# Will this change to a Trainium2 kernel pass its check?

The kernel runs 3 model parts in a row (wan, longf, mobilellm) on the 8 cores of one Trainium2 chip. It is written with Tile and Bass and kept as a source tree under src/, which a build step joins into one file. The check builds it, runs it in the instruction-level simulator with the race detector on, and compares the outputs with a reference. The source before the change passes.

## The change

~~~diff
--- a/src/schedule.py
+++ b/src/schedule.py
@@ -38,8 +38,6 @@
     consts.build(kit)
     begin(kit)
     norm.measure(kit)
-    norm.run(kit)
-    norm.rope_tables(kit)
     qkv.queries(kit)
     qkv.keys(kit)
     qkv.values(kit)
--- a/src/wan/norm.py
+++ b/src/wan/norm.py
@@ -45,51 +45,54 @@
             s.finish(dve, sb["x_half1"])
             s.finish(act, sb["ln_stat"], sb["eps6"])
             s.finish(s.pe, sb["heat"], kit.ps[1])
-def run(kit):
-    nc, sb = kit.nc, kit.sb
-    with section(kit, "wan norm turned") as s:
-        pe, dve, act = s.pe, s.dve, s.act
-        turned, emptied = {}, {}
-        def turn(b, k):
-            j = 12 * b + k
-            p = kit.bank16(j % 4)[:, 0:256]
-            if j >= 4:
-                pe.after(*emptied[j - 4])
-            for a in range(2):
-                last = nc.tensor.transpose(p[:, a * 128:(a + 1) * 128], tile(kit, 2 * b + a)[:, k * 128:(k + 1) * 128], sb["ident"][:])
-            turned[j] = pe.did(last)
-        def modulate(b, k):
-            j = 12 * b + k
-            p, out = kit.bank16(j % 4)[:, 0:256], sb[f"h_t{b}"][:, k, :]
-            scale, shift = sb["mod"][:, 12 + k:13 + k], sb["mod"][:, k:k + 1]
-            line = act if k % 5 in (0, 2) else dve
-            line.after(pe, turned[j])
-            if line is dve:
-                n = dve.did(nc.vector.tensor_scalar(out=out, in0=p, scalar1=scale, scalar2=shift, op0=ALU.mult, op1=ALU.add))
-            else:
-                n = act.did(nc.scalar.activation(out, p, ACT.Identity, scale=scale, bias=shift))
-            emptied[j] = (line, n)
-            if k >= C.KT - 4:
-                s.finish(line, sb[f"h_t{b}"])
+class Turned:
+    def __init__(self, kit, s):
+        self.kit, self.s, self.turned, self.emptied = kit, s, {}, {}
+    def begin(self):
+        kit, s = self.kit, self.s
         warm(kit, s, 4, 14)
         ready = mod.apply_first(kit, s, kit.bank(7)[:, 0:24])
-        act.after(dve, ready)
-        dve.after(dve, ready)
-        s.refill(dve, ready, "w_cq1")
-        for k in range(3):
-            turn(0, k)
-        for j in range(24):
-            modulate(j // 12, j % 12)
-            if j + 3 < 24:
-                turn((j + 3) // 12, (j + 3) % 12)
-        s.finish(pe, sb["x_half0"], sb["x_half1"], sb["ident"], sb["halves"], sb["mod_a_rows"], sb["heat"], kit.ps[2])
-        s.finish(dve, sb["mod"], sb["vecs"], kit.ps[0], kit.ps[1], kit.ps[3])
-        s.finish(act, kit.ps[1], kit.ps[0])
-def rope_tables(kit):
+        s.act.after(s.dve, ready)
+        s.dve.after(s.dve, ready)
+        s.refill(s.dve, ready, "w_cq1")
+    def psum(self, b, k):
+        return self.kit.bank16(4 * b + k % 4)[:, 0:256]
+    def turn(self, b, k):
+        kit, pe = self.kit, self.s.pe
+        if k >= 4:
+            pe.after(*self.emptied[b, k - 4])
+        for a in range(2):
+            last = kit.nc.tensor.transpose(self.psum(b, k)[:, a * 128:(a + 1) * 128], tile(kit, 2 * b + a)[:, k * 128:(k + 1) * 128], kit.sb["ident"][:])
+        self.turned[b, k] = pe.did(last)
+    def modulate(self, b, k):
+        nc, sb, line, p = self.kit.nc, self.kit.sb, self.s.act if k % 5 in (0, 2) else self.s.dve, self.psum(b, k)
+        scale, shift, out = sb["mod"][:, 12 + k:13 + k], sb["mod"][:, k:k + 1], sb[f"h_t{b}"][:, k, :]
+        line.after(self.s.pe, self.turned[b, k])
+        if line is self.s.dve:
+            n = line.did(nc.vector.tensor_scalar(out=out, in0=p, scalar1=scale, scalar2=shift, op0=ALU.mult, op1=ALU.add))
+        else:
+            n = line.did(nc.scalar.activation(out, p, ACT.Identity, scale=scale, bias=shift))
+        self.emptied[b, k] = (line, n)
+        self.s.touch(line, 4 * b + k % 4)
+    def run(self, b, ahead, step):
+        for k in range(C.KT + ahead):
+            if k < C.KT:
+                self.turn(b, k)
+                step()
+            if k >= ahead:
+                self.modulate(b, k - ahead)
+    def wait(self, b):
+        for line in (self.s.act, self.s.dve):
+            self.s.pe.after(line, max(n for (tiles, _), (by, n) in self.emptied.items() if tiles == b and by is line))
+    def finish(self):
+        s, sb = self.s, self.kit.sb
+        s.finish(s.pe, sb["x_half0"], sb["x_half1"], sb["ident"], sb["halves"], sb["mod_a_rows"], sb["heat"])
+        s.finish(s.dve, sb["mod"], sb["vecs"], sb["h_t0"], sb["h_t1"])
+        s.finish(s.act, sb["h_t0"], sb["h_t1"])
+def rope_tables(kit, s):
     nc, sb = kit.nc, kit.sb
-    with section(kit, "wan rotary tables") as s:
-        for a in range(2):
-            s.dve.did(nc.vector.tensor_copy(sb["cos2"][:, :, :, a], sb["cos"][:]))
-            s.dve.did(nc.vector.tensor_scalar(out=sb["sin2"][:, :, :, a], in0=sb["sin"][:], scalar1=-1.0 if a == 0 else 1.0, scalar2=None, op0=ALU.mult))
-        s.finish(s.dve, sb["cos"], sb["sin"], sb["cos2"], sb["sin2"])
+    for a in range(2):
+        s.dve.did(nc.vector.tensor_copy(sb["cos2"][:, :, :, a], sb["cos"][:]))
+        s.dve.did(nc.vector.tensor_scalar(out=sb["sin2"][:, :, :, a], in0=sb["sin"][:], scalar1=-1.0 if a == 0 else 1.0, scalar2=None, op0=ALU.mult))
+    s.finish(s.dve, sb["cos"], sb["sin"])
 
--- a/src/wan/qkv.py
+++ b/src/wan/qkv.py
@@ -2,14 +2,15 @@
 from src.common.exchange import gather, swap
 from src.common.lines import section
 from src.common.norms import rsqrt
-from src.wan import config as C, memkv, mod
+from src.wan import config as C, memkv, mod, norm
 from src.wan.bias import bias_row
 QUERIES, KEYS = 0, 1
-def project(kit, s, name, i, psum):
+def project(kit, s, name, i, psum, step=lambda k: None):
     w = [s.weights(f"w_{name}{j}") for j in range(2)] if i == 0 else [kit.stream.get(f"w_{name}{j}") for j in range(2)]
     if name != "v":
         bias_row(kit, psum, f"b_{name}")
     for k in range(C.KT):
+        step(k)
         h = kit.sb[f"h_t{i // 2}"][:, k, i % 2 * 128:i % 2 * 128 + 128]
         last = kit.nc.tensor.matmul(psum, lhsT=h, rhs=w[k // 6][:, k % 6, :], start=name == "v" and k == 0, stop=k == C.KT - 1)
     n = s.pe.did(last)
@@ -19,15 +20,16 @@
         if name != "v":
             s.refill(upto="w_cq1")
     return n
-def rotate(kit, s, which, i, psum, gain):
+def rotate(kit, s, which, i, psum, gain, n=None):
     nc, sb, dve, act = kit.nc, kit.sb, s.dve, s.act
     at = 4 * which + i
-    act.after(s.pe)
+    act.after(s.pe, n)
     act.after(act)
     act.did(nc.scalar.activation(sb["square"][:, 0:C.G], psum, ACT.Square, accum_out=sb["ssq"][:, at:at + 1]))
     dve.after(act)
     raw = sb["raw"][:, i % 2, :]
-    free = dve.did(nc.vector.tensor_tensor(out=raw, in0=psum, in1=sb[gain][:], op=ALU.mult))
+    dve.did(nc.vector.tensor_tensor(out=raw, in0=psum, in1=sb[gain][:], op=ALU.mult))
+    s.touch(dve, i)
     pairs = lambda x: x.rearrange("p (h f a) -> p h f a", h=3, a=2)
     cos = sb["cos2"][:, i, :, :].unsqueeze(1).to_broadcast([128, 3, 64, 2])
     dve.after(dve)
@@ -38,21 +40,40 @@
         dve.did(nc.vector.tensor_tensor(out=pairs(b)[:, :, :, x], in0=pairs(raw)[:, :, :, 1 - x], in1=sin, op=ALU.mult))
     dve.after(dve)
     dve.did(nc.vector.tensor_tensor(out=sb["rot"][:, which, i, :], in0=a, in1=b, op=ALU.add))
-    return free
 def rotated(kit, s, name, which, gain):
-    sb, free = kit.sb, {}
     for i in range(C.TILES):
-        p = kit.bank(2 * which + i % 2)[:, 0:C.G]
-        if i >= 2:
-            s.pe.after(s.dve, free[i - 2])
+        p = kit.bank(i)[:, 0:C.G]
         project(kit, s, name, i, p)
-        free[i] = rotate(kit, s, which, i, p, gain)
+        rotate(kit, s, which, i, p, gain)
+    rotated_all(kit, s, gain)
+def rotated_all(kit, s, gain):
+    sb = kit.sb
     s.finish(s.pe, sb["h_t0"], sb["h_t1"], sb["ones_sq"], sb["brow_g"])
     s.finish(s.act, sb["square"], sb["ssq"])
-    s.finish(s.dve, sb["raw"], sb["rope_a"], sb["rope_b"], sb["rot"], sb[gain], sb["cos2"], sb["sin2"], kit.ps[which])
+    s.finish(s.dve, sb["raw"], sb["rope_a"], sb["rope_b"], sb["rot"], sb[gain], sb["cos2"], sb["sin2"])
 def queries(kit):
     with section(kit, "wan queries") as s:
-        rotated(kit, s, "q", QUERIES, "g_q")
+        tiles, at, left = norm.Turned(kit, s), [kit.bank(i)[:, 0:C.G] for i in range(C.TILES)], iter(range(C.KT))
+        def turn(k):
+            if k % 2 == 0 and (j := next(left, None)) is not None:
+                tiles.turn(1, j)
+                tiles.modulate(1, j)
+        tiles.begin()
+        tiles.run(0, 3, lambda: None)
+        for _ in range(2):
+            turn(0)
+        tiles.wait(0)
+        project(kit, s, "q", 0, at[0], turn)
+        project(kit, s, "q", 1, at[1], turn)
+        norm.rope_tables(kit, s)
+        rotate(kit, s, QUERIES, 0, at[0], "g_q", s.pe.n - 1)
+        rotate(kit, s, QUERIES, 1, at[1], "g_q")
+        tiles.wait(1)
+        for i in range(2, C.TILES):
+            project(kit, s, "q", i, at[i])
+            rotate(kit, s, QUERIES, i, at[i], "g_q")
+        tiles.finish()
+        rotated_all(kit, s, "g_q")
 def keys(kit):
     nc, sb = kit.nc, kit.sb
     with gather(kit, [(sb["sum_rows"][:], sb["sum_row"][:]), mod.rows(kit, "mod_b")], "R p f -> S (R p) f"):
~~~

## Review

The diff moves the turning of the normalized rows into the queries section of src/wan/qkv.py, drops the release counts that rotate returned, and adds calls of s.touch. The first question is what touch, after, did, finish, refill and weights do in src/common/lines.py, which src/wan/qkv.py imports, since queries and its helpers call them.

~~~text
$ cat -n src/common/lines.py | sed -n '1,80p'
1	from contextlib import contextmanager
2	class Line:
3	    def __init__(self, engine, sem):
4	        self.engine, self.sem, self.n = engine, sem, 0
5	    def did(self, inst, by=1):
6	        inst.then_inc(self.sem, by)
7	        self.n += by
8	        return self.n
9	    def after(self, line, n=None):
10	        self.engine.wait_ge(line.sem, line.n if n is None else n)
11	class Section:
12	    def __init__(self, kit):
13	        nc, sem = kit.nc, kit.sems
14	        self.kit, self.done, self.loaded, self.read, self.groups, self.touched, self.recent = kit, {}, {}, {}, {}, {}, []
15	        self.pe, self.dve, self.act = Line(nc.tensor, sem["pe"]), Line(nc.vector, sem["dve"]), Line(nc.scalar, sem["act"])
16	        self.pool, self.sp = Line(nc.gpsimd, sem["pool"]), Line(nc.sync, sem["sp"])
17	    def finish(self, line, *tensors, n=None):
18	        self.done.setdefault((line.sem, line.n if n is None else n), []).extend(t[:] for t in tensors)
19	    def claim(self, line, *tensors):
20	        line.engine.clobber_nop([line.engine.lower_ap(t[:]) for t in tensors])
21	    def touch(self, line, *banks):
22	        for bank in banks:
23	            self.touched[line.sem, bank // 2] = line.n
24	    def load(self, group, tensor, parts, engine=None, reads=()):
25	        engine = engine or self.kit.nc.sync
26	        sem = self.kit.sems[group]
27	        entry = self.groups.setdefault(group, [sem, 0, []])
28	        for dst, src in parts:
29	            engine.dma_start(out=dst, in_=src).then_inc(sem, 16)
30	            entry[1] += 16
31	        entry[2] += [tensor, *reads]
32	    def weights(self, name, line=None):
33	        stream = self.kit.stream
34	        slot = stream.slot(name)
35	        if slot in self.loaded:
36	            (line or self.pe).engine.wait_ge(stream.sems[slot], self.loaded[slot])
37	        return stream.get(name)
38	    def drop(self, name, line=None, n=None, hold=False):
39	        stream, line = self.kit.stream, line or self.pe
40	        self.read[stream.slot(name)] = (line, line.n if n is None else n)
41	        stream.release(name)
42	        if not hold:
43	            self.refill()
44	    def release(self, name):
45	        self.kit.stream.release(name)
46	    def refill(self, line=None, n=None, upto=None, pace=None):
47	        stream = self.kit.stream
48	        if line:
49	            self.sp.after(line, n)
50	        while (slot := stream.free(upto)) is not None:
51	            if slot in self.read:
52	                self.sp.after(*self.read[slot])
53	            if pace and len(self.recent) >= pace:
54	                self.sp.engine.wait_ge(*self.recent[-pace])
55	            self.loaded[slot] = stream.issue(self.loaded.get(slot, 0))
56	            self.recent.append((stream.sems[slot], self.loaded[slot]))
57	    def prefetch(self, count):
58	        stream = self.kit.stream
59	        for _ in range(count):
60	            slot = stream.free(None)
61	            self.loaded[slot] = stream.issue()
62	    def keep(self, *names, line=None):
63	        stream, line = self.kit.stream, line or self.pe
64	        for name in names:
65	            self.read[stream.slot(name)] = (line, line.n)
66	    def close(self):
67	        stream = self.kit.stream
68	        for slot, (line, n) in self.read.items():
69	            if slot not in self.loaded:
70	                self.finish(line, stream.slots[slot], n=n)
71	        for (sem, pair), n in self.touched.items():
72	            self.done.setdefault((sem, n), []).append(self.kit.ps[pair][:])
73	        for line in (self.pe, self.dve, self.act, self.pool, self.sp):
74	            if line.n:
75	                self.done.setdefault((line.sem, line.n), [])
76	        for sem, n, tensors in self.groups.values():
77	            self.done.setdefault((sem, n), []).extend(t[:] for t in tensors)
78	        for slot, n in self.loaded.items():
79	            self.done.setdefault((stream.sems[slot], n), []).append(stream.slots[slot][:])
80	@contextmanager
~~~

Lines 21 to 23 record touch per pair of banks at the line's current count, and lines 71 to 72 pass that pair to done. What section, from line 81 on, does with done, and what its entry waits for, was not in those lines. The question now is what the context manager section in src/common/lines.py does with done.

~~~text
$ cat -n src/common/lines.py | sed -n '80,150p'
80	@contextmanager
81	def section(kit, name):
82	    s = Section(kit)
83	    with kit.tc.tile_critical(name=name, done=s.done):
84	        yield s
85	        s.close()
~~~

Lines 21 to 23 of src/common/lines.py record touch per pair of banks, and the diff makes rotated and queries in src/wan/qkv.py use banks 0 to 3. The question now is what project, rotated, queries and keys in src/wan/qkv.py before the change use of the banks and counts.

~~~text
$ cat -n src/wan/qkv.py | sed -n '1,80p'
1	from src.common.base import ACT, ALU
2	from src.common.exchange import gather, swap
3	from src.common.lines import section
4	from src.common.norms import rsqrt
5	from src.wan import config as C, memkv, mod
6	from src.wan.bias import bias_row
7	QUERIES, KEYS = 0, 1
8	def project(kit, s, name, i, psum):
9	    w = [s.weights(f"w_{name}{j}") for j in range(2)] if i == 0 else [kit.stream.get(f"w_{name}{j}") for j in range(2)]
10	    if name != "v":
11	        bias_row(kit, psum, f"b_{name}")
12	    for k in range(C.KT):
13	        h = kit.sb[f"h_t{i // 2}"][:, k, i % 2 * 128:i % 2 * 128 + 128]
14	        last = kit.nc.tensor.matmul(psum, lhsT=h, rhs=w[k // 6][:, k % 6, :], start=name == "v" and k == 0, stop=k == C.KT - 1)
15	    n = s.pe.did(last)
16	    if i == C.TILES - 1:
17	        s.drop(f"w_{name}0", hold=True)
18	        s.drop(f"w_{name}1", hold=True)
19	        if name != "v":
20	            s.refill(upto="w_cq1")
21	    return n
22	def rotate(kit, s, which, i, psum, gain):
23	    nc, sb, dve, act = kit.nc, kit.sb, s.dve, s.act
24	    at = 4 * which + i
25	    act.after(s.pe)
26	    act.after(act)
27	    act.did(nc.scalar.activation(sb["square"][:, 0:C.G], psum, ACT.Square, accum_out=sb["ssq"][:, at:at + 1]))
28	    dve.after(act)
29	    raw = sb["raw"][:, i % 2, :]
30	    free = dve.did(nc.vector.tensor_tensor(out=raw, in0=psum, in1=sb[gain][:], op=ALU.mult))
31	    pairs = lambda x: x.rearrange("p (h f a) -> p h f a", h=3, a=2)
32	    cos = sb["cos2"][:, i, :, :].unsqueeze(1).to_broadcast([128, 3, 64, 2])
33	    dve.after(dve)
34	    a, b = sb["rope_a"][:, i % 2, :], sb["rope_b"][:, i % 2, :]
35	    dve.did(nc.vector.tensor_tensor(out=pairs(a), in0=pairs(raw), in1=cos, op=ALU.mult))
36	    for x in range(2):
37	        sin = sb["sin2"][:, i, :, x].unsqueeze(1).to_broadcast([128, 3, 64])
38	        dve.did(nc.vector.tensor_tensor(out=pairs(b)[:, :, :, x], in0=pairs(raw)[:, :, :, 1 - x], in1=sin, op=ALU.mult))
39	    dve.after(dve)
40	    dve.did(nc.vector.tensor_tensor(out=sb["rot"][:, which, i, :], in0=a, in1=b, op=ALU.add))
41	    return free
42	def rotated(kit, s, name, which, gain):
43	    sb, free = kit.sb, {}
44	    for i in range(C.TILES):
45	        p = kit.bank(2 * which + i % 2)[:, 0:C.G]
46	        if i >= 2:
47	            s.pe.after(s.dve, free[i - 2])
48	        project(kit, s, name, i, p)
49	        free[i] = rotate(kit, s, which, i, p, gain)
50	    s.finish(s.pe, sb["h_t0"], sb["h_t1"], sb["ones_sq"], sb["brow_g"])
51	    s.finish(s.act, sb["square"], sb["ssq"])
52	    s.finish(s.dve, sb["raw"], sb["rope_a"], sb["rope_b"], sb["rot"], sb[gain], sb["cos2"], sb["sin2"], kit.ps[which])
53	def queries(kit):
54	    with section(kit, "wan queries") as s:
55	        rotated(kit, s, "q", QUERIES, "g_q")
56	def keys(kit):
57	    nc, sb = kit.nc, kit.sb
58	    with gather(kit, [(sb["sum_rows"][:], sb["sum_row"][:]), mod.rows(kit, "mod_b")], "R p f -> S (R p) f"):
59	        with section(kit, "wan keys") as s:
60	            ready = memkv.turn_memory(kit, s)
61	            rotated(kit, s, "k", KEYS, "g_k")
62	            memkv.keys(kit, s, kit.bank(7)[:, 0:C.G], ready)
63	            mod.second(kit, s, kit.bank(5)[:, 0:24], 0)
64	            p = kit.bank(0)[0:9, 0:128]
65	            s.pe.after(s.act)
66	            s.dve.after(s.pe, s.pe.did(nc.tensor.transpose(p, sb["ssq"][:], sb["ident_f"][:])))
67	            s.dve.did(nc.vector.tensor_copy(sb["sum_row"][:], p))
68	            s.finish(s.dve, sb["sum_row"], kit.ps[0])
69	            mod.second(kit, s, kit.bank(5)[:, 0:24], 1)
70	            mod.second_out(kit, s, kit.bank(5)[:, 0:24], kit.bank(6)[0:12, 0:256])
71	            s.finish(s.pe, sb["ssq"], sb["ident_f"], sb["ident"])
72	def diagonal(kit, s, out, column):
73	    return s.dve.did(kit.nc.vector.tensor_scalar(out=out, in0=kit.sb["ident"][:], scalar1=column, scalar2=None, op0=ALU.mult))
74	def feature_major(kit, s, which, name, banks, ready, free=()):
75	    nc, sb, (pe, dve, act), out_of = kit.nc, kit.sb, (s.pe, s.dve, s.act), []
76	    for h in range(C.HEADS):
77	        p = kit.bank(banks[h])
78	        if h < len(free) and free[h]:
79	            pe.after(*free[h])
80	        for i in range(C.TILES):
~~~

Section entry is tc.tile_critical with done. Line 66 of src/wan/qkv.py transposes into bank 0 in keys, and line 45 shows that keys used banks 2 and 3 before; now tiles 0 to 3 use banks 0 to 3. Hazard: bank 0 still read by the vector engine, and memkv.turn_memory may share banks 0 to 3. The question is which banks and waits src/wan/memkv.py has.

~~~text
$ cat -n src/wan/memkv.py | sed -n '1,80p'
1	from src.common.base import ACT, ALU
2	from src.common.exchange import gather
3	from src.wan import config as C
4	from src.wan.bias import bias_row
5	def project(kit, s, name, psum):
6	    bias_row(kit, psum, f"b_{name}")
7	    for i in range(2):
8	        w = s.weights(f"w_{name}{i}")
9	        for k in range(6):
10	            last = kit.nc.tensor.matmul(psum, lhsT=kit.sb["mem_t"][:, 6 * i + k, :], rhs=w[:, k, :], start=False, stop=i == 1 and k == 5)
11	        s.pe.did(last)
12	        s.drop(f"w_{name}{i}", hold=True)
13	def turn_memory(kit, s):
14	    nc, sb = kit.nc, kit.sb
15	    for q in range(3):
16	        p = kit.bank16(4 + q)
17	        for j in range(4):
18	            k = 4 * q + j
19	            last = nc.tensor.transpose(p[:, j * 128:(j + 1) * 128], sb["mem"][:, k * 128:(k + 1) * 128], sb["ident"][:])
20	        s.act.after(s.pe, s.pe.did(last))
21	        n = s.act.did(nc.scalar.activation(sb["mem_t"][:, 4 * q:4 * q + 4, :], p[:, 0:512].rearrange("p (a b) -> p a b", a=4), ACT.Copy))
22	    s.finish(s.pe, sb["mem"])
23	    s.finish(s.act, kit.ps[2], sb["mem_t"])
24	    return n
25	def keys(kit, s, psum, ready):
26	    nc, sb = kit.nc, kit.sb
27	    s.pe.after(s.act, ready)
28	    project(kit, s, "ck", psum)
29	    s.act.after(s.pe)
30	    s.act.after(s.act)
31	    n = s.act.did(nc.scalar.activation(sb["square"][:, 0:C.G], psum, ACT.Square, accum_out=sb["ssq"][:, 8:9]))
32	    s.finish(s.act, sb["square"], sb["ssq"], kit.ps[3])
33	    s.dve.after(s.act, n)
34	    s.dve.did(nc.vector.tensor_tensor(out=sb["mk"][:], in0=psum, in1=sb["g_ck"][:], op=ALU.mult))
35	    s.finish(s.dve, sb["mk"], sb["g_ck"], kit.ps[3])
36	def values(kit, s, psum):
37	    project(kit, s, "cv", psum)
38	    s.act.after(s.pe)
39	    return s.act.did(kit.nc.scalar.activation(kit.sb["memkv"][:, 3:6, :], psum.rearrange("p (a b) -> p a b", a=3), ACT.Copy))
40	def turn(kit, s, psum, diag):
41	    nc, sb = kit.nc, kit.sb
42	    for h in range(3):
43	        last = nc.tensor.matmul(psum[:, h * 128:(h + 1) * 128], lhsT=sb["mk"][:, h * 128:(h + 1) * 128], rhs=diag, start=True, stop=True)
44	    s.pe.did(last)
45	    s.act.after(s.pe)
46	    return s.act.did(nc.scalar.activation(sb["memkv"][:, 0:3, :], psum.rearrange("p (a b) -> p a b", a=3), ACT.Copy))
47	def share(kit):
48	    flat = lambda x, dims: x[:].rearrange(f"{dims} a f -> {dims} (a f)")
49	    return gather(kit, [(flat(kit.sb["memkv_all"], "p r"), flat(kit.sb["memkv"], "p"))], "R p f -> S p R f")
~~~

Lines 60 to 70 of src/wan/qkv.py call mod.second between the rotated tiles and the transpose into bank 0, and the diff calls mod.apply_first with bank 7, which tiles 2 and 3 of the turned rows reuse. The question now is which engines write and read these banks in src/wan/mod.py, and whether second makes the tensor engine wait for the vector engine.

~~~text
$ cat -n src/wan/mod.py | sed -n '1,80p'
1	from src.common.base import ACT, ALU, BF
2	from src.common.exchange import gather
3	from src.common.lines import section
4	from src.wan import config as C
5	def load(kit, s):
6	    sb, ins, act = kit.sb, kit.ins, kit.nc.scalar
7	    s.load("load_a", sb["cond_row"], [(sb["cond_row"][:], ins["wan_cond"][:, :])], act)
8	    rows, blocks = sb["vec_rows"], lambda x: x.rearrange("(a b) -> a b", b=128)
9	    s.load("load_a", rows, [
10	        (rows[0:72, :], blocks(ins["wan_b_mod"][:])), (rows[72:89, :], blocks(ins["wan_b_up"][0:2176])),
11	        (rows[89:90, :], blocks(ins["wan_b_up"][2112:2240])), (rows[90:93, :], blocks(ins["wan_b_v"][:])),
12	    ], act)
13	def partial(kit, s, names, per, blocks, psum, last_of_all=True):
14	    views = [s.weights(n) for n in names]
15	    for b in blocks:
16	        for k in range(3):
17	            w = views[k // per][:, k % per, b * 128:b * 128 + 128]
18	            last = kit.nc.tensor.matmul(psum[:, b:b + 1], lhsT=w, rhs=kit.sb["cond"][:, k:k + 1], start=k == 0, stop=k == 2)
19	    s.pe.did(last)
20	    for n in names if last_of_all else ():
21	        s.drop(n, hold=True)
22	def rows_out(kit, s, cols, psum, rows, psum_out):
23	    nc, parts = kit.nc, rows.shape[1]
24	    s.dve.after(s.pe)
25	    s.dve.did(nc.vector.tensor_copy(cols, psum))
26	    s.pe.after(s.dve)
27	    for i in range(parts):
28	        last = nc.tensor.transpose(psum_out[:, 128 * i:128 * i + 128], cols[:, 12 * i:12 * i + 12], kit.sb["ident_f"][:])
29	    s.dve.after(s.pe, s.pe.did(last))
30	    s.dve.did(nc.vector.tensor_copy(rows, psum_out.rearrange("p (a f) -> p a f", a=parts)))
31	def add_up(kit, s, rows, psum):
32	    return s.pe.did(kit.nc.tensor.matmul(psum, lhsT=rows, rhs=kit.sb["halves"][:], start=True, stop=True))
33	def vectors(kit, s):
34	    nc, sb, (pe, dve, act) = kit.nc, kit.sb, (s.pe, s.dve, s.act)
35	    cond, vecs = kit.bank(7)[:, 0:3], kit.bank16(6)[:, 0:93]
36	    for k in range(3):
37	        last = nc.tensor.matmul(cond[:, k:k + 1], lhsT=sb["cond_row"][0:1, k * 128:k * 128 + 128], rhs=sb["ones_sq"][0:1, 0:1], start=True, stop=True)
38	    act.after(pe, pe.did(last))
39	    act.did(nc.scalar.activation(sb["cond"][:], cond, ACT.Silu))
40	    s.finish(act, kit.ps[3])
41	    pe.did(nc.tensor.transpose(vecs, sb["vec_rows"][:, :], sb["ident"][0:93, 0:93]))
42	    dve.after(pe)
43	    dve.did(nc.vector.tensor_copy(sb["vecs"][:], vecs))
44	    s.finish(dve, sb["vecs"], kit.ps[3])
45	    pe.after(act)
46	    s.finish(pe, sb["cond_row"], sb["vec_rows"], sb["ident"], sb["ones_sq"])
47	def first(kit, s):
48	    sb = kit.sb
49	    cols, rows = kit.bank(5)[:, 0:12], kit.bank(4)[0:12, 0:128]
50	    partial(kit, s, ["w_mod_a0", "w_mod_a1"], 2, range(12), cols)
51	    rows_out(kit, s, sb["mod_a"][:], cols, sb["mod_a_row"][:], rows)
52	    s.finish(s.dve, sb["mod_a"], sb["mod_a_row"], kit.ps[2])
53	    s.finish(s.pe, sb["cond"], sb["ident_f"])
54	def rows(kit, name):
55	    flat = lambda x: x[:].rearrange("p a f -> p (a f)")
56	    return flat(kit.sb[f"{name}_rows"]), flat(kit.sb[f"{name}_row"])
57	def spread_first(kit):
58	    return gather(kit, [rows(kit, "mod_a")], "R p f -> S (R p) f")
59	def apply_first(kit, s, psum):
60	    nc, sb = kit.nc, kit.sb
61	    add_up(kit, s, sb["mod_a_rows"][:, 0, :], psum)
62	    s.dve.after(s.pe)
63	    s.dve.did(nc.vector.tensor_tensor(out=sb["mod"][:, 0:24], in0=psum, in1=sb["vecs"][:, 0:24], op=ALU.add))
64	    s.dve.after(s.dve)
65	    return s.dve.did(nc.vector.tensor_scalar(out=sb["mod"][:, 12:24], in0=sb["mod"][:, 12:24], scalar1=1.0, scalar2=None, op0=ALU.add))
66	def second(kit, s, cols, half):
67	    partial(kit, s, ["w_mod_b0", "w_mod_b1", "w_mod_b2"], 1, range(12 * half, 12 * half + 12), cols, half == 1)
68	def second_out(kit, s, cols, psum):
69	    sb = kit.sb
70	    rows_out(kit, s, sb["mod_b"][:], cols, sb["mod_b_row"][:], psum)
71	    s.finish(s.dve, sb["mod_b"], sb["mod_b_row"], kit.ps[2], kit.ps[3])
72	    s.finish(s.pe, sb["cond"], sb["ident_f"])
73	def sums(kit, s):
74	    nc, sb, psum = kit.nc, kit.sb, kit.bank(6)[:, 0:48]
75	    for i in range(2):
76	        add_up(kit, s, sb["mod_b_rows"][:, i, :], psum[:, 24 * i:24 * i + 24])
77	    s.dve.after(s.pe)
78	    order = lambda x, names: x.rearrange(f"p ({names} b) -> p t i b", t=2, i=2)
79	    n = s.dve.did(nc.vector.tensor_tensor(
80	        out=order(sb["mod"][:, 24:72], "t i"), in0=order(psum, "i t"), in1=order(sb["vecs"][:, 24:72], "t i"), op=ALU.add))
~~~

src/wan/memkv.py puts turn_memory in banks 4 to 6, and its line 27 makes the tensor engine wait for activation. So far line 65 of src/wan/qkv.py, before the transpose into bank 0, names only the activation line. The question is whether bias_row, called by both project functions, makes the tensor engine wait for the vector engine.

~~~text
$ cat -n src/wan/bias.py | sed -n '1,40p'
1	GROUPED = {"b_q": (0, 0), "b_k": (0, 384), "b_ck": (32, 384), "b_cv": (64, 0)}
2	WIDE = ("b_o", "b_cq")
3	def load(kit, s):
4	    sb, ins = kit.sb, kit.ins
5	    s.load("load_k", sb["brow_g"], [(sb["brow_g"][row:row + 1, col:col + 384], ins[f"wan_{name}"][:].unsqueeze(0)) for name, (row, col) in GROUPED.items()])
6	def load_gains(kit, s):
7	    for name, src in (("g_q", "g_qn"), ("g_k", "g_kn"), ("g_ck", "g_ckn")):
8	        s.load("load_c", kit.sb[name], [(kit.sb[name][:], kit.ins[f"wan_{src}"][:].partition_broadcast(128))])
9	def load_late(kit, s, engine):
10	    sb, ins = kit.sb, kit.ins
11	    s.load("load_e", sb["brow"], [(sb["brow"][32 * i:32 * i + 1, :], ins[f"wan_{name}"][:].unsqueeze(0)) for i, name in enumerate(WIDE)], engine)
12	def load_gain(kit, s):
13	    for name, src in (("g_cq", "g_cqn"), ("b_co", "b_co")):
14	        s.load("load_i", kit.sb[name], [(kit.sb[name][:], kit.ins[f"wan_{src}"][:].partition_broadcast(128))])
15	def load_down(kit, s):
16	    s.load("load_f", kit.sb["b_down"], [(kit.sb["b_down"][:], kit.ins["wan_b_down"][:].partition_broadcast(128))])
17	def bias_row(kit, psum, name, lo=0, n=384):
18	    if name in GROUPED:
19	        row, col = GROUPED[name]
20	        rhs = kit.sb["brow_g"][row:row + 1, col + lo:col + lo + n]
21	    else:
22	        row = 32 * WIDE.index(name)
23	        rhs = kit.sb["brow"][row:row + 1, lo:lo + n]
24	    kit.nc.tensor.matmul(psum, lhsT=kit.sb["ones_sq"][row:row + 1, :], rhs=rhs, start=True, stop=False)
~~~

The vector engine's read of bank 0 in rotate, at line 30 of src/wan/qkv.py, has so far no waiter on the tensor engine before the transpose at line 66. The hazard turns on how the simulator judges races: by order through semaphores or by simulated time. The question is where lib/concourse speaks of races.

~~~text
$ grep -rnE '[Rr]ace.?(detect|cond|check)|vector.?clock|happens.?before' lib/concourse
(library or docs, not printed)
~~~

Line 83 of src/common/lines.py passes done to tile_critical, and the diff drops several ps entries from finish in favour of touch. Hazard: a bank or a tile of the merged section freed too early, or a pair of banks never named. The question is where lib/concourse defines tile_critical.

~~~text
$ grep -rnE 'tile_critical|done_tensors|\bdone\b' lib/concourse
(library or docs, not printed)
~~~

bias_row at line 24 of src/wan/bias.py is a bare matrix product. The race grep pointed to race_detector.pyi, line 2 on. Open hazard: in keys, the vector read of bank 0 against the transpose there. The question is whether lib/concourse/race_detector.pyi states that a pair is judged by its semaphore order or by its simulated time.

~~~text
$ cat -n lib/concourse/race_detector.pyi | sed -n '1,70p'
(library or docs, not printed)
~~~

The grep for tile_critical pointed to lib/concourse/tile_rust.pyi, lines 849 to 854. Two things hang on it: whether the entry of keys waits for every reader of the banks that queries touched, and whether the body itself gets added ordering that would cover the transpose into bank 0. The question is what its page says of done and of waits inside a body.

~~~text
$ cat -n lib/concourse/tile_rust.pyi | sed -n '845,915p'
(library or docs, not printed)
~~~

Hazards of the merged section itself remain: warm with banks or heat, and the state left by measure before begin. The diff's hunk in src/wan/norm.py starts at line 45, and warm and tile lie outside it. The question is which banks and tiles tile and measure use there.

~~~text
$ cat -n src/wan/norm.py | sed -n '1,60p'
1	from src.common.base import ACT, ALU, EXP_SET
2	from src.common.lines import section
3	from src.common.norms import moments, normalize, rsqrt, stats
4	from src.common.warm import warm
5	from src.wan import config as C, mod
6	from src.wan.tokens import half
7	def load(kit, s, piece, engine, pid):
8	    x = kit.sb[f"x_half{piece}"]
9	    s.load(f"load_x{piece}", x, half(x, kit.ins["wan_x"], pid % 2, 2 * piece, 2), engine)
10	def load_rope(kit, s, engine, pid):
11	    for name in ("cos", "sin"):
12	        s.load("load_d", kit.sb[name], half(kit.sb[name], kit.ins[f"wan_{name}"], pid % 2, 0, 4), engine)
13	def tile(kit, i):
14	    return kit.sb[f"x_half{i // 2}"][:, i % 2, :]
15	def measure(kit):
16	    nc, sb = kit.nc, kit.sb
17	    with mod.spread_first(kit):
18	        with section(kit, "wan modulation a, norm") as s:
19	            act, dve = s.act, s.dve
20	            st = [sb["ln_stat"][:, 21 * i:21 * i + 21] for i in range(C.TILES)]
21	            ends = {}
22	            def look(i):
23	                for c in range(3):
24	                    stats(s, tile(kit, i), st[i], c, 3)
25	                moments(s, st[i], 3)
26	                act.after(dve)
27	                rsqrt(s, st[i][:, 20:21], st[i][:, 19:20], "eps6")
28	                ends[i] = act.n
29	            def divide(i):
30	                dve.after(act, ends[i])
31	                normalize(s, tile(kit, i), tile(kit, i), st[i][:, 18:19], st[i][:, 20:21])
32	            mod.vectors(kit, s)
33	            nc.scalar.preload_act_table_set(EXP_SET)
34	            warm(kit, s, 2, 8)
35	            look(0)
36	            look(1)
37	            mod.first(kit, s)
38	            divide(0)
39	            divide(1)
40	            s.finish(dve, sb["x_half0"])
41	            look(2)
42	            look(3)
43	            divide(2)
44	            divide(3)
45	            s.finish(dve, sb["x_half1"])
46	            s.finish(act, sb["ln_stat"], sb["eps6"])
47	            s.finish(s.pe, sb["heat"], kit.ps[1])
48	def run(kit):
49	    nc, sb = kit.nc, kit.sb
50	    with section(kit, "wan norm turned") as s:
51	        pe, dve, act = s.pe, s.dve, s.act
52	        turned, emptied = {}, {}
53	        def turn(b, k):
54	            j = 12 * b + k
55	            p = kit.bank16(j % 4)[:, 0:256]
56	            if j >= 4:
57	                pe.after(*emptied[j - 4])
58	            for a in range(2):
59	                last = nc.tensor.transpose(p[:, a * 128:(a + 1) * 128], tile(kit, 2 * b + a)[:, k * 128:(k + 1) * 128], sb["ident"][:])
60	            turned[j] = pe.did(last)
~~~

race_detector.pyi judges by order: two engines in one PSUM bank and quadrant with nothing ordering them is a conflict, reads included; the tile_critical page gave a signature without a word on added order. Lines 1 to 60 of src/wan/norm.py import warm; its body was not shown and stays open. The question is which tensor-engine waits in src/ could lie between rotate and line 66 in keys.

~~~text
$ grep -rnE 'pe\.after\(|tensor\.wait|pe\.engine|\.pe\)?\.engine|act\.after\((s\.)?dve' src
src/wan/norm.py:26:                act.after(dve)
src/wan/norm.py:57:                pe.after(*emptied[j - 4])
src/wan/norm.py:76:        act.after(dve, ready)
src/wan/query.py:14:        act.after(dve, ready[c])
src/wan/query.py:18:        pe.after(dve, ready[c])
src/wan/query.py:20:            pe.after(act, squared[bank])
src/wan/query.py:24:        pe.after(dve, dve.did(nc.vector.tensor_copy(sb[f"q2_t{c}"][:], blocks(kit.bank16(bank)))))
src/wan/query.py:26:            pe.after(act, squared[1])
src/wan/query.py:30:            act.after(dve, dve.did(nc.vector.tensor_reduce(out=total, in_=sb["cq"][:, 0:3], axis=AX.X, op=ALU.add)))
src/wan/cross.py:17:            last = pe.engine.matmul(p[:, j * 256:(j + 1) * 256], lhsT=sb[f"q2_t{g}"][:, j, :], rhs=keys, start=True, stop=True)
src/wan/cross.py:50:        pe.after(dve, ready)
src/wan/cross.py:52:            pe.after(act, self.emptied[g - 1][0])
src/wan/cross.py:53:            pe.after(dve, self.emptied[g - 1][1])
src/wan/cross.py:56:            last = pe.engine.matmul(t[:, b * 128:(b + 1) * 128], lhsT=sb["p2"][:, 4 * g + b // 2, b % 2 * 128:b % 2 * 128 + 128], rhs=sb["diag4"][:, b // 2, :], start=True, stop=True)
src/wan/cross.py:69:        pe.after(self.s.act, self.exped[min(g, 1)])
src/wan/cross.py:70:        pe.after(self.s.act, self.emptied[g][0])
src/wan/cross.py:74:                pe.after(dve, self.emptied[g][1])
src/wan/cross.py:76:                last = pe.engine.matmul(o[:, j * 128:(j + 1) * 128], lhsT=sb["memkv_all"][:, 2 * (h // 3) + t, 3 + h % 3, :], rhs=sb["p2_t"][:, 2 * h + t, :], start=t == 0, stop=t == 1)
src/wan/output.py:21:            pe.after(dve, ready)
src/wan/cross_output.py:26:            act.after(dve)
src/wan/cross_output.py:32:                    pe.after(dve, ready[k // 4])
src/wan/cross_output.py:35:                    pe.after(*emptied[k - 8])
src/wan/mod.py:26:    s.pe.after(s.dve)
src/wan/mod.py:45:    pe.after(act)
src/wan/up.py:35:                pe.after(act, freed[m - 8])
src/wan/attention.py:30:            self.s.pe.after(self.s.dve, self.pipe.freed[6])
src/wan/memkv.py:27:    s.pe.after(s.act, ready)
src/wan/qkv.py:47:            s.pe.after(s.dve, free[i - 2])
src/wan/qkv.py:65:            s.pe.after(s.act)
src/wan/qkv.py:79:            pe.after(*free[h])
src/wan/qkv.py:82:                pe.after(dve, ready[i])
src/wan/qkv.py:102:                    pe.after(act, free[i - 2])
src/wan/qkv.py:122:            pe.after(dve, last)
src/mobilellm/output.py:30:                act.after(dve, dve.did(nc.vector.tensor_copy(sb["m_xo"][:, j, :], psum(kit, j))))
src/mobilellm/output.py:41:            act.after(dve, copied)
src/mobilellm/output.py:43:            pe.after(dve, copied)
src/mobilellm/output.py:45:            pe.after(act, squared)
src/mobilellm/project.py:15:        pe.after(*self.copied[i])
src/mobilellm/project.py:25:        self.s.act.after(dve, dve.did(kit.nc.vector.tensor_copy(kit.sb["m_rstd"][:], p)))
src/mobilellm/project.py:52:        pe.after(self.s.dve, self.added[i])
(76 lines in all)
~~~

The grep, cut at 40 of 76 lines, shows qkv.py:47, which the diff deletes, and qkv.py:65 on the activation line; in src/wan/qkv.py, mod.py and memkv.py it shows no vector wait between rotate and the bank 0 transpose. The body of warm and the entry rule of tile_critical were not shown and stay open. The question is whether the race detector reports that bank 0 pair in keys.

## Verdict

1. The change merges the turning and rotary tables into queries and gives rotated banks 0 to 3. Old qkv.py:45 gave keys banks 2 and 3, with a vector wait at line 47.
2. Queries: wait(0) precedes the products in banks 0 to 3 and the reads of h_t0; wait(1) precedes those of h_t1. Bank 7 is safe: apply_first's vector read (mod.py:63-65) precedes ready, both modulating engines wait for ready, and wait(0) makes the tensor engine wait for them before tiles 2 and 3 first turn into bank 7. Count s.pe.n - 1 is the last turn inside the second projection, after the first projection's end. These are closed.
3. Keys: rotate for tile 0 reads bank 0 on the vector engine (qkv.py:30), and qkv.py:66 transposes into bank 0, partitions 0 to 8. Before, the keys projections did not use bank 0.
4. Now line 65 makes the tensor engine wait for activation alone. Activation waits for the tensor engine and itself (qkv.py:25-26, memkv.py:29-30), not for the vector engine's work in keys. bias_row holds no wait of its own; memkv.py:27 waits for activation; partial (mod.py:13-21) waits for weights; mod.py:26 comes after the transpose. The deleted line 47 has no successor.
5. race_detector.pyi:44-49 counts such unordered bank accesses as a conflict, reads included. This weighs most and likely fires.
6. Open: warm's body and tile_critical's entry waits; they weigh less.

Forecast: data race.

## The check

~~~text
tile_stack_wan_longf_mobilellm.py: 49 modules, 2576 lines
E   concourse.bass_interp.WorkerRaceCondition: Worker process crashed during simulation: 1 (exit code 1), 2 (exit code 1), 3 (exit code 1), 4 (exit code 1), 5 (exit code 1), 6 (exit code 1), 7 (exit code 1), 8 (exit code 1)
E   Worker 1 raised bass_rust.PsumBankConflict: PSUM bank conflict (core 0): PE WRITE(ps0) and the earlier DVE READ(ps0) both use PSUM bank 0, partitions 0-31, and nothing orders them: the earlier instruction is DVE instruction #72 and engine PE is only synchronized with DVE instructions through #71. Two engines may not access one 2048-byte PSUM bank within the same 32-partition quadrant at the same time, reads included and whether or not their bytes overlap (here partitions 0-127 on DVE and 0-8 on PE): the bank is one single-ported RAM per partition and the hardware does not arbitrate. On trn2 the NEFF runs to completion and NRT reports TRAINIUM_NC_ERROR_TYPE_PSUM_COLLISION (NRT_EXEC_COMPLETED_WITH_ERR, code 1004), a colliding read can return corrupted data and a colliding Activation or DVE write is mostly dropped; measured for every pairing of a PE write, an Activation read or write and a DVE read or write in one block, clean across quadrants and across banks. Order the two with a semaphore wait, or put them on different banks. (neuron-cc's scheduler fences such pairs, in a pass co
E   Prior Instruction I-855 : DVE TensorTensor wait:S[DMAHOSTGEN0_88]>=16 out=[dt.bfloat16@timed_kernel/raw_267_set:[[768, 128], [1, 384]]] in=[dt.float32@ps0_set:[[1024, 128], [1, 384]], dt.bfloat16@timed_kernel/g_k_232_set:[[384, 128], [1, 384]]] op=AluOpType.mult  update:S[dve]++1 layer=timed_kernel
E   Current Instruction I-990 :  PE Matmult wait:S[act]>=31 out=[dt.float32@ps0_set:[[1024, 9], [1, 128]]] in=[dt.float32@timed_kernel/ident_f_140_set:[[128, 128], [1, 128]], dt.float32@timed_kernel/ssq_297_set:[[9, 128], [1, 9]]] start_tensor_calc=True stop_tensor_calc=True is_transpose=True tile_size=(128, 32) tile_position=(0, 0)  update:S[pe]++1 layer=timed_kernel
E   Prior READ AP: PhysicalAccessPattern(ap=[[1024, 128], [1, 384]], offset=0, dtype=dt.float32, dynamic_ap_info=None, memref='ps0', memsetref='ps0_set', shape_register=None, bass_ap=None)
E   Current WRITE AP: PhysicalAccessPattern(ap=[[1024, 9], [1, 128]], offset=0, dtype=dt.float32, dynamic_ap_info=None, memref='ps0', memsetref='ps0_set', shape_register=None, bass_ap=None)
E   Prior Instruction Traceback:
E     File "test_sim_stack_wan_longf_mobilellm.py", line 1161, in test_tile_stack_wan_longf_mobilellm
E       _rtest()
E     File "test_sim_stack_wan_longf_mobilellm.py", line 867, in test_tile_stack_wan_longf_mobilellm
E       _ret = tile_stack_wan_longf_mobilellm_kernel(tc, ins, outs)
E     File "src/main.py:7, in tile_stack_wan_longf_mobilellm_kernel
E       schedule__run(tc, ins, outs)
E     File "src/schedule.py:103, in schedule__run
E       schedule__wan_layer(kit, y0)
E     File "src/schedule.py:42, in schedule__wan_layer
E       wan_qkv__keys(kit)
E     File "src/wan/qkv.py:82, in wan_qkv__keys
E       wan_qkv__rotated(kit, s, "k", wan_qkv__KEYS, "g_k")
E     File "src/wan/qkv.py:47, in wan_qkv__rotated
E       wan_qkv__rotate(kit, s, which, i, p, gain)
E     File "src/wan/qkv.py:31, in wan_qkv__rotate
E       dve.did(nc.vector.tensor_tensor(out=raw, in0=psum, in1=sb[gain][:], op=common_base__ALU.mult))
E   Current Instruction Traceback:
E     File "test_sim_stack_wan_longf_mobilellm.py", line 1161, in test_tile_stack_wan_longf_mobilellm
E       _rtest()
E     File "test_sim_stack_wan_longf_mobilellm.py", line 867, in test_tile_stack_wan_longf_mobilellm
E       _ret = tile_stack_wan_longf_mobilellm_kernel(tc, ins, outs)
E     File "src/main.py:7, in tile_stack_wan_longf_mobilellm_kernel
E       schedule__run(tc, ins, outs)
E     File "src/schedule.py:103, in schedule__run
E       schedule__wan_layer(kit, y0)
E     File "src/schedule.py:42, in schedule__wan_layer
E       wan_qkv__keys(kit)
E     File "src/wan/qkv.py:87, in wan_qkv__keys
E       s.dve.after(s.pe, s.pe.did(nc.tensor.transpose(p, sb["ssq"][:], sb["ident_f"][:])))
E   (The other workers' errors are in this exception's `raised`, and on stderr.)
1 failed
~~~

## Finding the cause

The run reports a PSUM bank conflict: the transpose into bank 0 (I-990) waits for act 31, and nothing orders the earlier vector read of bank 0 (I-855) before it. memkv.py uses banks 4 to 6 first in keys, with activation as their reader. The question is the exact text of keys in the changed src/wan/qkv.py, and which banks the code after it uses.

~~~text
$ cat -n src/wan/qkv.py | sed -n '77,150p'
77	def keys(kit):
78	    nc, sb = kit.nc, kit.sb
79	    with gather(kit, [(sb["sum_rows"][:], sb["sum_row"][:]), mod.rows(kit, "mod_b")], "R p f -> S (R p) f"):
80	        with section(kit, "wan keys") as s:
81	            ready = memkv.turn_memory(kit, s)
82	            rotated(kit, s, "k", KEYS, "g_k")
83	            memkv.keys(kit, s, kit.bank(7)[:, 0:C.G], ready)
84	            mod.second(kit, s, kit.bank(5)[:, 0:24], 0)
85	            p = kit.bank(0)[0:9, 0:128]
86	            s.pe.after(s.act)
87	            s.dve.after(s.pe, s.pe.did(nc.tensor.transpose(p, sb["ssq"][:], sb["ident_f"][:])))
88	            s.dve.did(nc.vector.tensor_copy(sb["sum_row"][:], p))
89	            s.finish(s.dve, sb["sum_row"], kit.ps[0])
90	            mod.second(kit, s, kit.bank(5)[:, 0:24], 1)
91	            mod.second_out(kit, s, kit.bank(5)[:, 0:24], kit.bank(6)[0:12, 0:256])
92	            s.finish(s.pe, sb["ssq"], sb["ident_f"], sb["ident"])
93	def diagonal(kit, s, out, column):
94	    return s.dve.did(kit.nc.vector.tensor_scalar(out=out, in0=kit.sb["ident"][:], scalar1=column, scalar2=None, op0=ALU.mult))
95	def feature_major(kit, s, which, name, banks, ready, free=()):
96	    nc, sb, (pe, dve, act), out_of = kit.nc, kit.sb, (s.pe, s.dve, s.act), []
97	    for h in range(C.HEADS):
98	        p = kit.bank(banks[h])
99	        if h < len(free) and free[h]:
100	            pe.after(*free[h])
101	        for i in range(C.TILES):
102	            if h == 0:
103	                pe.after(dve, ready[i])
104	            last = nc.tensor.matmul(p[:, i * 128:(i + 1) * 128], lhsT=sb["rot"][:, which, i, h * 128:(h + 1) * 128], rhs=sb["diag8"][:, 4 * which + i, :], start=True, stop=True)
105	        line = dve if h == 1 else act
106	        line.after(pe, pe.did(last))
107	        out = sb[f"{name}{h}"]
108	        n = line.did(nc.scalar.activation(out[:], p, ACT.Copy) if line is act else nc.vector.tensor_copy(out[:], p))
109	        s.touch(line, banks[h])
110	        s.finish(line, out)
111	        out_of.append((line, n))
112	    return out_of
113	def values(kit):
114	    nc, sb = kit.nc, kit.sb
115	    with swap(kit, [*((sb[f"k_oth{h}"][:], sb[f"k_own{h}"][:]) for h in range(C.HEADS)), (sb["v_oth"][:], sb["v_own"][:])]):
116	        with section(kit, "wan values") as s:
117	            pe, dve, act, free = s.pe, s.dve, s.act, {}
118	            s.claim(dve, sb["diag8"], sb["diag_m"], sb["k_own1"], sb["q_t1"])
119	            s.claim(act, sb["rstd"], sb["v_own"], *(sb[f"{x}{h}"] for x in ("k_own", "q_t") for h in (0, 2)))
120	            def tile(i):
121	                p = kit.bank(4 + i % 2)[:, 0:C.G]
122	                if i >= 2:
123	                    pe.after(act, free[i - 2])
124	                act.after(pe, project(kit, s, "v", i, p))
125	                free[i] = act.did(nc.scalar.activation(sb["v_own"][:, i, :], p, ACT.Copy))
126	                s.touch(act, 4 + i % 2)
127	            for i in range(3):
128	                tile(i)
129	            psum = kit.bank(7)[:, 0:9]
130	            act.after(pe, pe.did(nc.tensor.matmul(psum, lhsT=sb["sum_rows"][:], rhs=sb["pick"][:], start=True, stop=True)))
131	            dve.after(act, rsqrt(s, sb["rstd"][:], psum, "eps6", 1.0 / C.D))
132	            ready = [diagonal(kit, s, sb["diag8"][:, 4 + i, :], sb["rstd"][:, 4 + i:5 + i]) for i in range(C.TILES)]
133	            tile(3)
134	            s.finish(act, sb["v_own"])
135	            left = feature_major(kit, s, KEYS, "k_own", (0, 1, 2), ready)
136	            dve.did(nc.vector.tensor_scalar(out=sb["rstd"][:, 0:4], in0=sb["rstd"][:, 0:4], scalar1=C.SCALE, scalar2=None, op0=ALU.mult))
137	            dve.after(dve)
138	            ready = [diagonal(kit, s, sb["diag8"][:, i, :], sb["rstd"][:, i:i + 1]) for i in range(C.TILES)]
139	            last = diagonal(kit, s, sb["diag_m"][:], sb["rstd"][:, 8:9])
140	            memkv.values(kit, s, kit.bank(6)[:, 0:C.G])
141	            s.touch(act, 6)
142	            feature_major(kit, s, QUERIES, "q_t", (3, 0, 1), ready, (None, *left[:2]))
143	            pe.after(dve, last)
144	            memkv.turn(kit, s, kit.bank(7)[:, 0:C.G], sb["diag_m"][:])
145	            s.touch(act, 7)
146	            s.finish(act, sb["memkv"], sb["eps6"])
147	            s.finish(dve, sb["diag8"], sb["diag_m"], sb["rstd"])
148	            s.finish(pe, sb["h_t0"], sb["h_t1"], sb["ones_sq"], sb["brow_g"], sb["mem_t"], sb["rot"], sb["sum_rows"], sb["pick"], sb["ident"], sb["mk"], *kit.ps)
~~~

The lines show that in keys line 85 takes bank 0, which by the diff rotated now fills for tile 0, and that values takes banks 4 and 5 in a later section. Bank 4 was read in keys by turn_memory's activation copy, for which line 86 waits. The question is whether the transpose in bank 4, with ps[2] in finish, passes the check.

The message names the transpose of ssq (I-990, changed qkv.py:87) writing bank 0 while the vector multiply of rotate (I-855, line 31 in the traceback) reads bank 0 unordered. The change set this off with p = kit.bank(i) in rotated: keys tile 0 now lies in bank 0, where it was bank 2, and the wait of the tensor engine for free[i - 2] is deleted. Line 86 waits for the activation engine (act 31), which never waits for the vector engine's work of keys in rotate or memkv.keys; the tensor engine is known ordered only through DVE instruction 71, and the read is 72. Bank 4 avoids this: turn_memory fills it, the activation engine reads it (memkv.py:16-21), and line 86 waits for that engine. In keys, rows_out uses banks 5 and 6.

~~~diff
--- a/src/wan/qkv.py
+++ b/src/wan/qkv.py
@@ -82,11 +82,11 @@
             rotated(kit, s, "k", KEYS, "g_k")
             memkv.keys(kit, s, kit.bank(7)[:, 0:C.G], ready)
             mod.second(kit, s, kit.bank(5)[:, 0:24], 0)
-            p = kit.bank(0)[0:9, 0:128]
+            p = kit.bank(4)[0:9, 0:128]
             s.pe.after(s.act)
             s.dve.after(s.pe, s.pe.did(nc.tensor.transpose(p, sb["ssq"][:], sb["ident_f"][:])))
             s.dve.did(nc.vector.tensor_copy(sb["sum_row"][:], p))
-            s.finish(s.dve, sb["sum_row"], kit.ps[0])
+            s.finish(s.dve, sb["sum_row"], kit.ps[2])
             mod.second(kit, s, kit.bank(5)[:, 0:24], 1)
             mod.second_out(kit, s, kit.bank(5)[:, 0:24], kit.bank(6)[0:12, 0:256])
             s.finish(s.pe, sb["ssq"], sb["ident_f"], sb["ident"])
~~~

The bank 0 conflict should vanish, because the sums are transposed in bank 4, whose earlier activation reads line 86 awaits. The check likely passes; the part least certain is the section boundary of values, whose entry waits rest on touched pairs 0 and 1 and on ps[2].

~~~text
tile_stack_wan_longf_mobilellm.py: 49 modules, 2576 lines
Relative error of output 0 in the simulator: 2.555e-03
Relative error of output 1 in the simulator: 5.157e-03
Relative error of output 2 in the simulator: 6.198e-03
1 passed
~~~

The fix was run again with one part left out at a time (lines of the changed kernel):
- src/wan/qkv.py:85: needed; without it: E   concourse.bass_interp.WorkerRaceCondition: Worker process crashed during simulation: 1 (exit code 1), 2 (exit code 1), 3 (exit code 1), 4 (exit code 1), 5 (exit code 1), 6 (exit code 1), 7 (exit c
- src/wan/qkv.py:89: not needed, the check passes without it.

What is left of the fix, which passes:

~~~diff
--- a/src/wan/qkv.py
+++ b/src/wan/qkv.py
@@ -82,7 +82,7 @@
             rotated(kit, s, "k", KEYS, "g_k")
             memkv.keys(kit, s, kit.bank(7)[:, 0:C.G], ready)
             mod.second(kit, s, kit.bank(5)[:, 0:24], 0)
-            p = kit.bank(0)[0:9, 0:128]
+            p = kit.bank(4)[0:9, 0:128]
             s.pe.after(s.act)
             s.dve.after(s.pe, s.pe.did(nc.tensor.transpose(p, sb["ssq"][:], sb["ident_f"][:])))
             s.dve.did(nc.vector.tensor_copy(sb["sum_row"][:], p))
~~~

## Why

In src/wan/qkv.py the change makes rotated place tile i in bank i and deletes the tensor engine's wait for free[i - 2]. In keys, the vector multiply of rotate for tile 0 now reads bank 0, into which ssq is later transposed; the wait just before that transpose names semaphore act alone (31). The run reported PsumBankConflict: the read is DVE instruction 72, and PE was synchronized with DVE through 71. With the transpose in bank 4 the check passed; without that line it ended in WorkerRaceCondition again, while the ps[2] edit was not needed. The runs do not separate the new bank placement from the deleted wait.

In these versions, the transpose of ssq behind its act wait failed in a bank that the vector engine had read earlier in keys, and held in banks without such a read.

Read before the verdict: src/common/lines.py:1-80, src/common/lines.py:80-150, src/wan/qkv.py:1-80, src/wan/memkv.py:1-80, src/wan/mod.py:1-80, src/wan/bias.py:1-40, lib/concourse/race_detector.pyi:1-70, lib/concourse/tile_rust.pyi:845-915, src/wan/norm.py:1-60.
